# Will this change to a Trainium2 kernel pass its check?

The kernel runs 3 model parts in a row (nomic, lumina, bloom560) on the 8 cores of one Trainium2 chip. It is written with Tile and Bass and kept as a source tree under src/, which a build step joins into one file. The check builds it, runs it in the instruction-level simulator with the race detector on, and compares the outputs with a reference. The source before the change passes.

## The change

~~~diff
--- a/src/common/attention.py
+++ b/src/common/attention.py
@@ -78,8 +78,9 @@
         self.turned = self.free["low", i % 2] = pipe.mark("tensor", last)
     def copy_rows(self, i, b):
         nc, pipe = self.nc, self.pipe
-        pipe.wait("scalar", self.turned)
-        made = pipe.mark("scalar", nc.scalar.copy(b.q[64:65, b.q0 : b.q0 + b.w], self.mix[i % 2][64:65, : b.w]))
+        engine, copy = ("vector", nc.vector.tensor_copy) if self.single else ("scalar", nc.scalar.copy)
+        pipe.wait(engine, self.turned)
+        made = pipe.mark(engine, copy(b.q[64:65, b.q0 : b.q0 + b.w], self.mix[i % 2][64:65, : b.w]))
         self.ready[i] = self.free["mix", i % 2] = made
     def next_st(self):
         slot = self.n_st % 2
@@ -123,7 +124,7 @@
             self.nc.tensor.matmul(self.mix[1][:], self.consts.ident, self.consts.low[:].rearrange("p m n -> p (m n)"), start=True, stop=True)
     def run(self, blocks):
         tiles, self.waiting = self.nk // P, []
-        turn_at = lambda i: tiles // 2 if i else tiles - 3
+        turn_at = lambda i: tiles - 4 if i else tiles - 3
         plan = []
         for i in range(1, len(blocks)):
             units, last = self.score_units(i, blocks[i]), turn_at(i - 1) - 3
@@ -146,6 +147,8 @@
                 self.end(i - 1, blocks[i - 1], (0, 2, 3).index(t))
             if t == turn_at(i) + 1 and i + 1 < len(blocks):
                 self.copy_rows(i + 1, blocks[i + 1])
+            if t in (1, 3):
+                take(g)
             if g + 2 < len(steps):
                 self.scores_t(*steps[g + 2])
             add()
--- a/src/common/pipe.py
+++ b/src/common/pipe.py
@@ -13,7 +13,7 @@
         self.count[engine] += 1
         return engine, self.count[engine]
     def wait(self, engine, *marks):
-        for mark in marks:
+        for mark in (m for x in marks for m in (x if isinstance(x, list) else [x])):
             if mark is not None and self.seen[engine][mark[0]] < mark[1]:
                 getattr(self.nc, engine).wait_ge(self.sems[mark[0]], mark[1])
                 self.seen[engine][mark[0]] = mark[1]
--- a/src/lumina/ahead.py
+++ b/src/lumina/ahead.py
@@ -5,7 +5,7 @@
         self.own_mod, self.fold, self.vecs = own_mod, fold, vecs
         self.tables = tables.Tables(nc, arena, consts, nat, vecs)
     def hooks(self):
-        return {0: self._begin, 8: self._modulate, **self.tables.hooks(9), 17: self._columns, **self.fold.hooks(18)}
+        return {0: self._begin, **self.tables.hooks(4), 11: self._modulate, 17: self._columns, **self.fold.hooks(18)}
     def _begin(self):
         self.own_mod.multiply((0, 1))
         self.own_mod.load()
--- a/src/lumina/qkv.py
+++ b/src/lumina/qkv.py
@@ -3,7 +3,7 @@
 from src.lumina.config import BLOCK, COLS, HALF_CHUNKS, HEADS, TOKENS
 from src.lumina.fold import V
 TILES = ((2, "qk"), (1, "k"), (0, "q"))
-UNITS_BEHIND = {5: 1, 6: 1, 7: 1, 8: 1}
+UNITS_BEHIND = {5: 1, 6: 1, 7: 2}
 class Heads:
     def __init__(self, nc, arena, consts, x, fold, tables):
         self.nc, self.consts, self.x = nc, consts, x
@@ -85,6 +85,8 @@
         self.pv = att.mix[1][:, : 2 * COLS].rearrange("p (t n) -> p t n", t=2)
         att.n_score = 1
         for s in range(n + 3):
+            if 0 <= s - 3 < n:
+                self.place(s - 3)
             if 0 <= s - 1 < n:
                 self.norm(s - 1)
             if s < n:
@@ -93,15 +95,15 @@
                 self.rotate(s - 2)
             if 2 <= s < 2 + TOKENS // P // 2:
                 self.values(2 * (s - 2))
-            if 0 <= s - 3 < n:
-                self.place(s - 3)
-            if 0 <= s - 1 < n:
+            if s == n - 1:
                 self.apply(s - 1)
             att.free["score", 0], att.free["score", 1] = self.at("ln", n - 1), self.at("normed", n - 2)
             for _ in range(UNITS_BEHIND.get(s, 0)):
                 maxima.pop(0)()
+            if 0 <= s - 1 < n and s != n - 1:
+                self.apply(s - 1)
         for i in range(2):
-            att.free["st", i] = self.marks["home1", n - 2 + i]
+            att.free["st", i] = [self.marks[f"home{h}", n - 2 + i] for h in range(2)]
             att.free["prob", i], att.free["inv", i] = self.marks["turned", n - 1], self.marks["normed", n - 1]
         att.twins_free = self.marks["home0", n - 1]
         att.free["mix", 0], att.free["mix", 1] = self.marks["normed", n - 1], self.marks["v", TOKENS // P - 2]
--- a/src/nomic/attend.py
+++ b/src/nomic/attend.py
@@ -2,7 +2,6 @@
 from src.common.attention import Attention, Block, halves
 from src.common.kinds import ALU, BF, P
 from src.nomic.config import BLOCK, KEY_CHUNK, MAIN, QUERY_BLOCKS, REST, SCALE, SHARED_BLOCKS, TOKENS
-VALUES_BEHIND = (1, 3, 5)
 def _own_store(send, q0, w):
     n = REST if q0 < 256 else MAIN
     if q0 < 256:
@@ -32,10 +31,11 @@
     pipe.begin()
     with tc.tile_critical(name="n_att", done=pipe.done):
         att.begin()
-        for n, unit in enumerate(att.score_units(0, blocks[0])):
+        values = heads.values(att)
+        for unit in att.score_units(0, blocks[0]):
             unit()
-            if n in VALUES_BEHIND:
-                heads.values(att, VALUES_BEHIND.index(n))
+            next(values)
+        list(values)
         att.run(blocks)
         pipe.close(att.tiles() + [(v, ("tensor", "scalar")), (consts.mask, ("vector",)), *[(x, ("tensor", "vector", "scalar")) for x in q],
                                   *[(x, ("tensor", "vector")) for x in [*k, *twins[0], *twins[1]]],
--- a/src/nomic/qkv.py
+++ b/src/nomic/qkv.py
@@ -36,7 +36,7 @@
         span = slice(n0, n0 + w)
         homes = [x[0:64, span] for x in self.k] if which else [self.q[0][0:64, span], self.both[64:128, span]]
         for h, home in enumerate(homes):
-            (nc.scalar.copy if u % 2 else nc.vector.tensor_copy)(home, ps[64 * h : 64 * h + 64])
+            (nc.vector.tensor_copy if u in (2, 4) else nc.scalar.copy)(home, ps[64 * h : 64 * h + 64])
     def shared_half(self):
         nc, high = self.nc, slice(64, 128)
         for at, lo, hi, n in ((128, 256, 768, 512), (0, 0, 128, 128)):
@@ -44,16 +44,21 @@
             for i, first in enumerate((lo, hi)):
                 nc.tensor.matmul(ps[:], self.pick[high, i, high], self.both[high, first : first + n], start=i == 0, stop=i == 1)
             nc.scalar.copy(self.q[1][0:64, at : at + n], ps[:])
-    def values(self, att, g):
-        nc, pipe, t0, slot = self.nc, att.pipe, 4 * g, g % 2
-        n, ps = min(4, TILES - t0), att.mix[slot][:].rearrange("p (t n) -> p t n", n=P)
-        pipe.wait("tensor", att.free.get(("mix", slot)))
-        for t in range(n):
-            tok = slice((t0 + t) * P, (t0 + t + 1) * P)
-            last = project.accumulate(nc, ps[:, t, :], ((self.xt[:, c, tok], self.sel[2][:, c, :]) for c in range(CHUNKS)))
-        pipe.wait("scalar", pipe.mark("tensor", last))
-        nc.scalar.copy(self.v[:, t0 : t0 + n, 0, 0:64], ps[:, :n, 0:64])
-        att.free["mix", slot] = pipe.mark("scalar", nc.scalar.copy(self.v[:, t0 : t0 + n, 1, 64:128], ps[:, :n, 64:128]))
+    def values(self, att):
+        nc, pipe = self.nc, att.pipe
+        for t0 in range(0, TILES, 4):
+            slot, n = t0 // 4 % 2, min(4, TILES - t0)
+            ps = att.mix[slot][:].rearrange("p (t n) -> p t n", n=P)
+            pipe.wait("tensor", att.free.get(("mix", slot)))
+            for t in range(n):
+                tok = slice((t0 + t) * P, (t0 + t + 1) * P)
+                last = project.accumulate(nc, ps[:, t, :], ((self.xt[:, c, tok], self.sel[2][:, c, :]) for c in range(CHUNKS)))
+                if t < n - 1:
+                    yield
+            pipe.wait("scalar", pipe.mark("tensor", last))
+            nc.scalar.copy(self.v[:, t0 : t0 + n, 0, 0:64], ps[:, :n, 0:64])
+            att.free["mix", slot] = pipe.mark("scalar", nc.scalar.copy(self.v[:, t0 : t0 + n, 1, 64:128], ps[:, :n, 64:128]))
+            yield
     def run(self, tiles, raw, tables):
         nc = self.nc
         project.keep_warm(nc, self.arena, self.consts, "turn", 16, 1)
@@ -66,11 +71,14 @@
             for i in range(2):
                 nc.vector.tensor_scalar(self.pick[:, i, :], self.consts.ident, self.consts.mask[:, i : i + 1], None, ALU.mult)
         units = [(which, n) for which in (0, 1) for n in range(len(SPANS))]
+        project.keep_warm(nc, self.arena, self.consts, "turn", 20, 1)
         select(0)
         base.widen(0)
         self.project(*units[0])
         self.project(*units[1])
         select(1)
+        select(2)
+        pick()
         self.cos = base.turn(0, "tab")
         base.widen(1)
         self.project(*units[2])
@@ -84,9 +92,6 @@
                 self.project(*units[u + 4])
             if u:
                 self.place(u - 1, *units[u - 1])
-            if u == 1:
-                pick()
             if u == 3:
                 self.shared_half()
-                select(2)
 
~~~

## Review

The change moves copies between engines, reorders placement and shifts hooks in src/common/attention.py and other files. The first question is how src/common/attention.py waits on marks and frees its slots.

~~~text
$ cat -n src/common/attention.py | sed -n '1,80p'
1	from typing import Any, Callable, NamedTuple
2	from src.common.kinds import ACT, ALU, AX, BF, EXP_SET, F32, P
3	class Block(NamedTuple):
4	    q: Any
5	    k: Any
6	    v: Callable
7	    q0: int
8	    w: int
9	    top: bool
10	    store: Callable
11	    home: Any = None
12	    twin: Any = None
13	def halves(top):
14	    low, high = slice(0, 64), slice(64, 128)
15	    return (low, high) if top else (high, low)
16	class Attention:
17	    def __init__(self, arena, pipe, consts, tag, nk, chunk, scale, prob1=None):
18	        self.nc, self.pipe, self.consts, self.nk, self.chunk, self.scale = arena.nc, pipe, consts, nk, chunk, scale
19	        self.score = [arena.bank(f"score{i}", [P, 1024]) for i in range(2)]
20	        self.st = [arena.bank(f"st{i}", [P, 512]) for i in range(2)]
21	        self.mix = [arena.bank(f"mix{i}", [P, 512]) for i in range(2)]
22	        self.probs = [arena.tile(f"{tag}_prob{i}", [P, nk // P, 512], BF) for i in range(1 if prob1 else 2)]
23	        self.prob = [[tile[:, t, :] for t in range(nk // P)] for tile in self.probs] + ([prob1] if prob1 else [])
24	        self.inv = [arena.tile(f"{tag}_inv{i}", [P, 512], F32) for i in range(2)]
25	        self.single = nk == chunk
26	        self.neg = None if self.single else arena.tile(tag + "_neg", [P, 2, nk // chunk, 4], F32)
27	        self.low = arena.tile(tag + "_low", [P, 2, 4], BF)
28	        self.maxima, self.ready, self.twinned = {}, {}, {}
29	        self.twins_free = None
30	        self.free = {}
31	        self.n_score = self.n_st = 0
32	        self.stored = {}
33	    def tiles(self):
34	        all3 = ("tensor", "vector", "scalar")
35	        out = [(t, ("tensor", "vector")) for t in self.score] + [(t, ("tensor", "vector", "scalar")) for t in self.probs]
36	        out += [(t, all3) for t in self.st]
37	        out += [(t, all3) for t in self.mix] + [(t, ("vector", "scalar")) for t in self.inv]
38	        out += [] if self.single else [(self.neg, ("vector",))]
39	        return out + [(self.low, ("tensor", "vector")), (self.consts.low, ("tensor",))]
40	    def score_units(self, i, b):
41	        def unit(t, c):
42	            slot = self.n_score % 2
43	            self.n_score += 1
44	            ps = self.score[slot]
45	            self.pipe.wait("tensor", self.free.get(("score", slot)))
46	            rows, half = slice(b.q0 + t * P, b.q0 + (t + 1) * P), self.chunk // 2
47	            both = ps[:].rearrange("p (h n) -> p h n", h=2)[:, :, :half]
48	            split = i > 0
49	            if split:
50	                self.pipe.wait("tensor", self.twinned[id(b.twin)])
51	            for h in range(2):
52	                part, k0 = slice(64 * h, 64 * h + 64) if split else slice(0, P), c * self.chunk + h * half
53	                q, k = (b.twin[0], b.twin[1][part, c * half : (c + 1) * half]) if split and h else (b.q, b.k[part, k0 : k0 + half])
54	                last = self.nc.tensor.matmul(both[:, h], q[part, rows], k, start=True, stop=True)
55	            self.pipe.wait("vector", self.pipe.mark("tensor", last), self.free.get(("low", i % 2)) if self.single else None)
56	            out = self.low[:, i % 2, t : t + 1] if self.single else self.neg[:, i % 2, c, t : t + 1]
57	            best = self.nc.vector.reduce_max(out, both, AX.XY, negate=True)
58	            self.free["score", slot] = self.maxima[i] = self.pipe.mark("vector", best)
59	        return [lambda t=t, c=c: unit(t, c) for c in range(self.nk // self.chunk) for t in range(b.w // P)]
60	    def make_twin(self, b):
61	        half = self.chunk // 2
62	        q, k = (x[64:128, :] for x in b.twin)
63	        src = b.k[0:64, :].rearrange("p (c h n) -> p c h n", h=2, n=half)[:, :, 1]
64	        self.pipe.wait("vector", self.twins_free)
65	        self.nc.vector.tensor_copy(q, b.q[0:64, :])
66	        last = self.nc.vector.tensor_copy(k.rearrange("p (c n) -> p c n", n=half), src)
67	        self.twinned[id(b.twin)] = self.pipe.mark("vector", last)
68	    def rows(self, i, b):
69	        nc, pipe, n, ps = self.nc, self.pipe, b.w // P, self.mix[i % 2]
70	        low, made = self.low[:, i % 2, :n], self.maxima[i]
71	        if not self.single:
72	            neg = self.neg[:, i % 2]
73	            pipe.wait("vector", made, self.free.get(("low", i % 2)))
74	            made = pipe.mark("vector", nc.vector.tensor_tensor(low, neg[:, 0, :n], neg[:, 1, :n], ALU.min))
75	        pipe.wait("tensor", made, self.free.get(("mix", i % 2)))
76	        for t in range(n):
77	            last = nc.tensor.matmul(ps[64:65, t * P : (t + 1) * P], low[:, t : t + 1], self.consts.ident, start=True, stop=True)
78	        self.turned = self.free["low", i % 2] = pipe.mark("tensor", last)
79	    def copy_rows(self, i, b):
80	        nc, pipe = self.nc, self.pipe
~~~

Lines 40 to 79 show the score units wait on free score slots, and tiles() lists engines per tile. What do copy_rows, run and end wait on?

~~~text
$ cat -n src/common/attention.py | sed -n '79,158p'
79	    def copy_rows(self, i, b):
80	        nc, pipe = self.nc, self.pipe
81	        pipe.wait("scalar", self.turned)
82	        made = pipe.mark("scalar", nc.scalar.copy(b.q[64:65, b.q0 : b.q0 + b.w], self.mix[i % 2][64:65, : b.w]))
83	        self.ready[i] = self.free["mix", i % 2] = made
84	    def next_st(self):
85	        slot = self.n_st % 2
86	        self.n_st += 1
87	        self.pipe.wait("tensor", self.free.get(("st", slot)))
88	        return slot, self.st[slot]
89	    def scores_t(self, i, b, t):
90	        slot, ps = self.next_st()
91	        self.pipe.wait("tensor", self.ready[i])
92	        one = self.nc.tensor.matmul(ps[:, : b.w], b.k[:, t * P : (t + 1) * P], b.q[:, b.q0 : b.q0 + b.w], start=True, stop=True)
93	        self.waiting.append((slot, self.pipe.mark("tensor", one)))
94	    def step(self, i, b, t, tiles):
95	        nc, pipe, (slot, done) = self.nc, self.pipe, self.waiting.pop(0)
96	        mix, prob = self.mix[i % 2], self.prob[i % 2]
97	        pipe.wait("scalar", done, self.free.get(("prob", i % 2)) if t == 0 else None)
98	        made = pipe.mark("scalar", nc.scalar.activation(prob[t][:, : b.w], self.st[slot][:, : b.w], ACT.Exp, scale=self.scale))
99	        self.free["st", slot] = made
100	        def add():
101	            pipe.wait("tensor", made, self.free.get(("mix", i % 2)) if t == 0 else None)
102	            last = nc.tensor.matmul(mix[:, : b.w], b.v(t), prob[t][:, : b.w], start=t == 0, stop=t == tiles - 1)
103	            if t == tiles - 1:
104	                self.free["prob", i % 2] = pipe.mark("tensor", last)
105	        return add
106	    def end(self, i, b, part):
107	        nc, pipe, (good, sums) = self.nc, self.pipe, halves(b.top)
108	        mix, inv = self.mix[i % 2], self.inv[i % 2]
109	        if part == 0:
110	            pipe.wait("scalar", self.free["prob", i % 2], self.free.get(("inv", i % 2)))
111	            self.inverted = pipe.mark("scalar", nc.scalar.activation(inv[good, : b.w], mix[sums, : b.w], ACT.Ln))
112	        elif part == 1:
113	            pipe.wait("scalar", self.inverted)
114	            self.inverted = pipe.mark("scalar", nc.scalar.activation(inv[good, : b.w], inv[good, : b.w], ACT.Exp, scale=-1.0))
115	        else:
116	            pipe.wait("vector", self.inverted)
117	            last = pipe.mark("vector", b.store(nc.vector, mix[good, : b.w], inv[good, : b.w]))
118	            self.free["mix", i % 2] = self.free["inv", i % 2] = last
119	            self.stored[id(b.home)] = (b.home, last)
120	    def begin(self, warm=0):
121	        self.nc.scalar.preload_act_table_set(EXP_SET)
122	        for _ in range(warm):
123	            self.nc.tensor.matmul(self.mix[1][:], self.consts.ident, self.consts.low[:].rearrange("p m n -> p (m n)"), start=True, stop=True)
124	    def run(self, blocks):
125	        tiles, self.waiting = self.nk // P, []
126	        turn_at = lambda i: tiles // 2 if i else tiles - 3
127	        plan = []
128	        for i in range(1, len(blocks)):
129	            units, last = self.score_units(i, blocks[i]), turn_at(i - 1) - 3
130	            first = tiles if i > 1 else last + 2
131	            plan += [(tiles * (i - 1) + last - (len(units) - 1 - n) * first // len(units), unit) for n, unit in enumerate(units)]
132	            if all(b.twin is not blocks[i].twin for b in blocks[1:i]):
133	                plan.insert(max(0, len(plan) - len(units) - 2), (plan[max(0, len(plan) - len(units) - 2)][0], lambda b=blocks[i]: self.make_twin(b)))
134	        def take(g):
135	            while plan and plan[0][0] <= g:
136	                plan.pop(0)[1]()
137	        self.rows(0, blocks[0])
138	        self.copy_rows(0, blocks[0])
139	        steps = [(i, b, t) for i, b in enumerate(blocks) for t in range(tiles)]
140	        for step in steps[:2]:
141	            self.scores_t(*step)
142	        take(-1)
143	        for g, (i, b, t) in enumerate(steps):
144	            add = self.step(i, b, t, tiles)
145	            if i and t in (0, 2, 3):
146	                self.end(i - 1, blocks[i - 1], (0, 2, 3).index(t))
147	            if t == turn_at(i) + 1 and i + 1 < len(blocks):
148	                self.copy_rows(i + 1, blocks[i + 1])
149	            if g + 2 < len(steps):
150	                self.scores_t(*steps[g + 2])
151	            add()
152	            take(g)
153	            if t == turn_at(i) and i + 1 < len(blocks):
154	                self.rows(i + 1, blocks[i + 1])
155	        for part in range(3):
156	            self.end(i, b, part)
157	def bufs(make, tag, nk, chunk, first, last, probs=2):
158	    out = [make(f"{tag}_prob{i}", nk // P * 1024, first, last) for i in range(probs)]
~~~

The lines of attention.py up to 79 define the slots but not how a mark becomes a semaphore count. How do mark, wait, begin and close in src/common/pipe.py work?

~~~text
$ cat -n src/common/pipe.py | sed -n '1,60p'
1	ENGINES = ("tensor", "vector", "scalar")
2	class Pipe:
3	    def __init__(self, tc, name):
4	        self.nc = tc.nc
5	        self.sems = {e: tc.alloc_semaphore(f"{name}_{e}") for e in ENGINES}
6	        self.begin()
7	    def begin(self):
8	        self.count = dict.fromkeys(ENGINES, 0)
9	        self.seen = {e: dict.fromkeys(ENGINES, 0) for e in ENGINES}
10	        self.done = {}
11	    def mark(self, engine, inst):
12	        inst.then_inc(self.sems[engine], 1)
13	        self.count[engine] += 1
14	        return engine, self.count[engine]
15	    def wait(self, engine, *marks):
16	        for mark in marks:
17	            if mark is not None and self.seen[engine][mark[0]] < mark[1]:
18	                getattr(self.nc, engine).wait_ge(self.sems[mark[0]], mark[1])
19	                self.seen[engine][mark[0]] = mark[1]
20	    def close(self, tiles, early=()):
21	        for engine in ENGINES:
22	            mine = [tile[:] for tile, engines in tiles if engine in engines]
23	            if self.count[engine]:
24	                self.done[(self.sems[engine], self.count[engine])] = mine
25	        for tile, (engine, count) in early:
26	            self.done.setdefault((self.sems[engine], count), []).append(tile[:])
~~~

Marks in pipe.py count each engine's own marked instructions, and close() lists a tile under the final counts of the engines named with it, or under the mark given in early. Open hazards: the vector write of row 64 by copy_rows, st and score frees, and hook order. The last lines did not cover the lumina side of the change. Which marks and waits does src/lumina/qkv.py set for norm, rotate, values, place and apply?

~~~text
$ cat -n src/lumina/qkv.py | sed -n '1,80p'
1	from src.common import project
2	from src.common.kinds import ACT, ALU, BF, P
3	from src.lumina.config import BLOCK, COLS, HALF_CHUNKS, HEADS, TOKENS
4	from src.lumina.fold import V
5	TILES = ((2, "qk"), (1, "k"), (0, "q"))
6	UNITS_BEHIND = {5: 1, 6: 1, 7: 1, 8: 1}
7	class Heads:
8	    def __init__(self, nc, arena, consts, x, fold, tables):
9	        self.nc, self.consts, self.x = nc, consts, x
10	        self.tables, self.mats, self.turns = tables.base.tables, tables.mats, tables.tile
11	        self.wf, self.bias, self.bv = fold.out, fold.bias, fold.bv
12	        self.v = arena.tile("l_v", [P, TOKENS // P, HEADS, 128], BF)
13	        for h in range(HEADS):
14	            nc.gpsimd.memset(self.v[:, :, h, 0:64] if h == 1 else self.v[:, :, h, 64:128], 1.0)
15	        self.q, self.k = ([arena.tile(f"l_{key}{h}", [P, TOKENS], BF) for h in range(HEADS)] for key in "qk")
16	        for tile in self.q + self.k:
17	            nc.gpsimd.memset(tile[64:128, :], 0.0)
18	        for tile in self.k:
19	            nc.gpsimd.memset(tile[64:65, :], 1.0)
20	        self.eps = arena.eps[1e-6]
21	        self.homes = {"k": self.k[0:2], "q": self.q[0:2], "qk": (self.q[2], self.k[2])}
22	        self.units = [(at, gain, b) for at, gain in TILES for b in range(2)]
23	        self.marks = {}
24	    def at(self, what, u):
25	        return self.marks.get((what, u))
26	    def project(self, u):
27	        at, _, b = self.units[u]
28	        self.pipe.wait("tensor", self.at("normed", u - 3))
29	        out = self.ps[u % 3].rearrange("p (r n) -> p r n", n=BLOCK)
30	        for c in range(HALF_CHUNKS):
31	            last = self.nc.tensor.matmul(out, self.wf[:, c, 128 * at : 128 * at + 128], self.x[:, 4 * b : 4 * b + 4, c, :],
32	                                         start=c == 0, stop=c == HALF_CHUNKS - 1)
33	        self.pipe.wait("scalar", self.pipe.mark("tensor", last), self.at("ms", u - 2))
34	        one = self.nc.scalar.activation(self.sq[u % 2], self.ps[u % 3], ACT.Square, bias=self.bias[:, at : at + 1])
35	        self.marks["sq", u] = self.pipe.mark("scalar", one)
36	    def values(self, t0):
37	        nc, pipe, v = self.nc, self.pipe, self.v
38	        pipe.wait("tensor", self.at("v", t0 - 2))
39	        for t in range(2):
40	            pairs = [(self.x[:, t0 + t, c, :], self.wf[:, c, V]) for c in range(HALF_CHUNKS)]
41	            last = project.accumulate(nc, self.pv[:, t, :], pairs + [(self.consts.ones_b[0:1, :], self.bv[0:1, :])])
42	        pipe.wait("scalar", pipe.mark("tensor", last))
43	        parts = self.pv.rearrange("p t (h e) -> p t h e", e=64)
44	        nc.scalar.copy(v[:, t0 : t0 + 2, 0:3:2, 0:64], parts[:, :, 0:3:2, :])
45	        self.marks["v", t0] = pipe.mark("scalar", nc.scalar.copy(v[:, t0 : t0 + 2, 1, 64:128], parts[:, :, 1, :]))
46	    def norm(self, u):
47	        nc, pipe, i = self.nc, self.pipe, u % 2
48	        pipe.wait("tensor", self.marks["sq", u], self.at("ln", u - 2))
49	        self.marks["ms", u] = pipe.mark("tensor", nc.tensor.matmul(self.ms[i], self.consts.head_mean, self.sq[i], start=True, stop=True))
50	        pipe.wait("scalar", self.marks["ms", u], self.at("normed", u - 2))
51	        self.marks["ln", u] = pipe.mark("scalar", nc.scalar.activation(self.rms[i], self.ms[i], ACT.Ln, bias=self.eps))
52	        pipe.wait("scalar", self.marks["ln", u])
53	        self.marks["rms", u] = pipe.mark("scalar", nc.scalar.activation(self.rms[i], self.rms[i], ACT.Exp, scale=-0.5))
54	    def apply(self, u):
55	        nc, pipe, i = self.nc, self.pipe, u % 2
56	        pipe.wait("vector", self.marks["rms", u])
57	        at = self.units[u][0]
58	        one = nc.vector.scalar_tensor_tensor(self.nrm[i], self.ps[u % 3], self.bias[:, at : at + 1], self.rms[i], ALU.add, ALU.mult)
59	        self.marks["normed", u] = pipe.mark("vector", one)
60	    def rotate(self, u):
61	        nc, pipe, i = self.nc, self.pipe, u % 2
62	        _, gain, b = self.units[u]
63	        span = slice(512 * b, 512 * b + 512)
64	        pipe.wait("vector", self.marks["normed", u], self.at("turned", u - 2))
65	        for to, table in zip((self.a[i], self.b[i]), self.tables):
66	            one = nc.vector.tensor_tensor(to, self.nrm[i], table[:, span], ALU.mult)
67	        pipe.wait("tensor", pipe.mark("vector", one), self.at("home0", u - 2), self.at("home1", u - 2))
68	        nc.tensor.matmul(self.turn[i], self.mats[gain][0], self.a[i], start=True, stop=False)
69	        one = nc.tensor.matmul(self.turn[i], self.mats[gain][1], self.b[i], start=False, stop=True)
70	        self.marks["turned", u] = pipe.mark("tensor", one)
71	    def place(self, u):
72	        nc, pipe, i = self.nc, self.pipe, u % 2
73	        _, gain, b = self.units[u]
74	        span = slice(512 * b, 512 * b + 512)
75	        for h, (engine, copy) in enumerate((("scalar", nc.scalar.copy), ("vector", nc.vector.tensor_copy))):
76	            pipe.wait(engine, self.marks["turned", u])
77	            one = copy(self.homes[gain][h][0:64, span], self.turn[i][64 * h : 64 * h + 64])
78	            self.marks[f"home{h}", u] = pipe.mark(engine, one)
79	    def run(self, att, maxima):
80	        n, self.pipe = len(self.units), att.pipe
~~~

The first part of src/lumina/qkv.py leaves the loop that the change reorders. Which order do the stages of run and the handover of free slots have at the end of src/lumina/qkv.py?

~~~text
$ cat -n src/lumina/qkv.py | sed -n '81,140p'
81	        self.sq, self.nrm, self.a, self.b = (att.prob[0][2 * i : 2 * i + 2] for i in range(4))
82	        self.rms = [tile[:] for tile in att.inv]
83	        self.ms, self.turn = [att.score[0][:, 512 * i : 512 * i + 512] for i in range(2)], [t[:] for t in att.st]
84	        self.ps = [att.score[1][:, 0:512], att.score[1][:, 512:1024], att.mix[0][:]]
85	        self.pv = att.mix[1][:, : 2 * COLS].rearrange("p (t n) -> p t n", t=2)
86	        att.n_score = 1
87	        for s in range(n + 3):
88	            if 0 <= s - 1 < n:
89	                self.norm(s - 1)
90	            if s < n:
91	                self.project(s)
92	            if 0 <= s - 2 < n:
93	                self.rotate(s - 2)
94	            if 2 <= s < 2 + TOKENS // P // 2:
95	                self.values(2 * (s - 2))
96	            if 0 <= s - 3 < n:
97	                self.place(s - 3)
98	            if 0 <= s - 1 < n:
99	                self.apply(s - 1)
100	            att.free["score", 0], att.free["score", 1] = self.at("ln", n - 1), self.at("normed", n - 2)
101	            for _ in range(UNITS_BEHIND.get(s, 0)):
102	                maxima.pop(0)()
103	        for i in range(2):
104	            att.free["st", i] = self.marks["home1", n - 2 + i]
105	            att.free["prob", i], att.free["inv", i] = self.marks["turned", n - 1], self.marks["normed", n - 1]
106	        att.twins_free = self.marks["home0", n - 1]
107	        att.free["mix", 0], att.free["mix", 1] = self.marks["normed", n - 1], self.marks["v", TOKENS // P - 2]
108	    def tiles(self):
109	        return (
110	            [(t, ("tensor", "vector", "scalar")) for t in [*self.q, *self.k, self.x, self.wf]]
111	            + [(t, ("vector",)) for t in self.tables] + [(t, ("tensor",)) for t in (self.turns, self.bv, self.consts.ones_b)]
112	            + [(self.v, ("tensor", "scalar")), (self.bias, ("scalar", "vector")), (self.consts.eps, ("scalar",))]
113	        )
~~~

With n = 6 units in src/lumina/qkv.py, rotate of stage 7 makes tensor wait on vector behind the two earlier maxima, so the reset of the free marks at stage 7 loses nothing, and rows(0) waits for the last maximum after the reset at stage 8; the lumina tiles list names q for vector. The hook order in src/lumina/ahead.py is still open: what are the steps at hooks 0, 8, 9 and 17?

~~~text
$ cat -n src/lumina/ahead.py | sed -n '1,60p'
1	from src.lumina import modulation, tables
2	class Ahead:
3	    def __init__(self, nc, tc, arena, consts, own_mod, fold, nat, vecs):
4	        self.nc, self.tc, self.arena, self.consts = nc, tc, arena, consts
5	        self.own_mod, self.fold, self.vecs = own_mod, fold, vecs
6	        self.tables = tables.Tables(nc, arena, consts, nat, vecs)
7	    def hooks(self):
8	        return {0: self._begin, 8: self._modulate, **self.tables.hooks(9), 17: self._columns, **self.fold.hooks(18)}
9	    def _begin(self):
10	        self.own_mod.multiply((0, 1))
11	        self.own_mod.load()
12	    def _modulate(self):
13	        self.own_mod.multiply((2, 3))
14	        self.own_mod.share(self.tc, self.consts, self.vecs)
15	    def _columns(self):
16	        self.mod, scale_a, self.scale_m = modulation.columns(self.nc, self.arena, self.consts, self.own_mod.every)
17	        self.fold.begin(scale_a, *modulation.shift_low(self.nc, self.arena, self.mod))
~~~

A key given twice would lose a hook. Which keys and accesses does src/lumina/tables.py give?

~~~text
$ cat -n src/lumina/tables.py | sed -n '1,70p'
1	from src.common import rope
2	from src.common.kinds import ALU, BF, P
3	from src.lumina.config import TOKENS
4	GAINS = ("q", "k", "qk")
5	def load(arena, stream, ins):
6	    return rope.load_tables(arena, stream, "l", ins["lumina_cos"], ins["lumina_sin"], TOKENS)
7	class Tables:
8	    def __init__(self, nc, arena, consts, nat, vecs):
9	        self.nc, self.consts, self.vecs, self.mats = nc, consts, vecs, {}
10	        self.base = rope.Tables(nc, arena, consts, "l", nat, pairs=True)
11	        self.tile = arena.tile("l_turns", [P, len(GAINS), 2, P], BF)
12	    def scale(self):
13	        for i, key in enumerate(GAINS):
14	            self.mats[key] = [self.tile[:, i, j, :] for j in range(2)]
15	            for to, mat in zip(self.mats[key], (self.consts.ident, self.consts.turn_pair)):
16	                self.nc.vector.tensor_scalar(to, mat, self.vecs[key], None, ALU.mult)
17	    def hooks(self, t):
18	        steps = [lambda i=i, h=h: self.base.widen(i, h) for i in range(2) for h in range(2)]
19	        steps += [lambda i=i: self.base.turn(i) for i in range(2)] + [self.scale]
20	        return {t + n: step for n, step in enumerate(steps)}
~~~

Placement of tiles was not shown yet. How does src/common/arena.py give bytes and banks to tiles, and what decides that two may share them?

~~~text
$ cat -n src/common/arena.py | sed -n '1,80p'
1	import random
2	from typing import NamedTuple
3	from src.common.kinds import BANK, F32
4	class Buf(NamedTuple):
5	    name: str
6	    nbytes: int
7	    first: str
8	    last: str
9	class Banks(NamedTuple):
10	    first: int
11	    size: int
12	    slots: int
13	def _place(spans, key):
14	    placed, top = [], 0
15	    for name, size, lo, hi in sorted(spans, key=key):
16	        spot = 0
17	        for start, end in sorted((s, s + n) for _, s, n, l, h in placed if l <= hi and h >= lo):
18	            if start - spot >= size:
19	                break
20	            spot = max(spot, end)
21	        placed.append((name, spot, size, lo, hi))
22	        top = max(top, spot + size)
23	    return {name: spot for name, spot, *_ in placed}, top
24	def layout(bufs, stages, limit, tries=400):
25	    when = {s: i for i, s in enumerate(stages)}
26	    spans = [(b.name, -(-b.nbytes // 64) * 64, when[b.first], when[b.last]) for b in bufs]
27	    assert len({s[0] for s in spans}) == len(spans) and all(lo <= hi for _, _, lo, hi in spans)
28	    noise = random.Random(0)
29	    for n in range(tries):
30	        weight = {s[0]: 1 + (noise.random() * 2 if n else 0) for s in spans}
31	        at, top = _place(spans, lambda s: (-s[1] * (s[3] - s[2] + 1) ** (n % 3 / 2) * weight[s[0]], s))
32	        if top <= limit:
33	            return at
34	    raise AssertionError(f"the plan does not fit in {limit} bytes")
35	class Arena:
36	    def __init__(self, tc, sbuf, psum, bufs, banks, stages):
37	        self.tc, self.nc, self._sbuf, self._psum = tc, tc.nc, sbuf, psum
38	        self.at = layout(bufs, stages, tc.nc.sbuf_bytes_remaining - 1024)
39	        self.banks, self.untaken = banks, {b.name for b in bufs}
40	        self.eps = {}
41	    def tile(self, name, shape, dtype, bufs=1):
42	        self.untaken.discard(name)
43	        return self._sbuf.tile(list(shape), dtype, name=name, tag=name, bufs=bufs, offset=self.at[name])
44	    def bank(self, name, shape, dtype=F32):
45	        first, size, slots = self.banks[name]
46	        return self._psum.tile(list(shape), dtype, name=name, tag=f"{name}_{size}", bufs=slots, offset=first * BANK)
47	    def check(self):
48	        assert not self.untaken, f"planned but not used: {sorted(self.untaken)}"
~~~

Hook keys become 0, 4 to 10, 11 and 17 on. How does src/lumina/modulation.py load, multiply and share its weights?

~~~text
$ cat -n src/lumina/modulation.py | sed -n '1,80p'
1	from src.common import exchange, vectors
2	from src.common.kinds import ACT, ALU, BF, F32, P
3	from src.lumina.config import CHUNKS, DIM, MOD_COLS, SCALE_A, SCALE_M, SHIFT_A
4	def load_vectors(nc, arena, ins):
5	    gq, gk = ins["lumina_g_qn"], ins["lumina_g_kn"]
6	    return vectors.Columns(nc, arena, "l_vec", [
7	        ("cond", ins["lumina_cond"].rearrange("a d -> (a d)")), ("b_mod", ins["lumina_b_mod"]),
8	        ("q", (gq, gq)), ("k", (gk, gk)), ("qk", (gq, gk)),
9	    ])
10	class OwnPart:
11	    def __init__(self, nc, arena, stream, ins):
12	        self.nc, self.arena, self.stream = nc, arena, stream
13	        self.src = ins["lumina_w_mod"].rearrange("(c p) n -> p c n", p=P)
14	        self.parts = []
15	    def load(self):
16	        for _ in range(2):
17	            c0 = 3 * len(self.parts)
18	            w = self.arena.tile("l_wmod", [P, 3, MOD_COLS * P], BF, bufs=2)
19	            self.parts.append(self.stream.load(w, [(w[:], self.src[:, c0 : c0 + 3, :])]))
20	    def activate(self, vecs):
21	        self.cond = self.arena.tile("l_cond", [P, CHUNKS], BF)
22	        self.nc.scalar.activation(self.cond[:], vecs["cond"], ACT.Silu)
23	    def multiply(self, parts):
24	        nc = self.nc
25	        if parts[0] == 0:
26	            self.ps = self.arena.bank("mod", [P, MOD_COLS])
27	        for i in parts:
28	            for m in range(MOD_COLS):
29	                for c in range(3):
30	                    k = 3 * i + c
31	                    nc.tensor.matmul(self.ps[:, m : m + 1], self.parts[i][:, c, m * P : (m + 1) * P], self.cond[:, k : k + 1],
32	                                     start=k == m == 0, stop=k == CHUNKS - 1 and m == MOD_COLS - 1)
33	    def share(self, tc, consts, vecs):
34	        nc, arena = self.nc, self.arena
35	        mine = arena.tile("l_mymod", [P, MOD_COLS], F32)
36	        nc.vector.tensor_tensor(mine[:], self.ps[:], vecs["b_mod"], ALU.add)
37	        turned = arena.bank("mod", [MOD_COLS, P])
38	        nc.tensor.transpose(turned[:], mine[:], consts.ident_f)
39	        row = arena.tile("l_modrow", [MOD_COLS, P], F32)
40	        nc.vector.tensor_copy(row[:], turned[:])
41	        every = nc.dram_tensor("l_mod_all", [8, MOD_COLS, P], F32)
42	        exchange.all_gather(tc, every[:, :, :], row[:], "R c p -> S R c p")
43	        self.every = every.rearrange("r c p -> (r c) p")
44	def columns(nc, arena, consts, every):
45	    rows = arena.tile("l_modrows", [72, P], F32)
46	    nc.gpsimd.dma_start(out=rows[:], in_=every)
47	    ps = arena.bank("vec", [P, 72])
48	    nc.tensor.transpose(ps[:], rows[:], consts.ident_f[:72, :72])
49	    mod = arena.tile("l_mod", [P, 72], F32)
50	    nc.vector.tensor_copy(mod[:], ps[:])
51	    one = arena.tile("l_scale1", [P, 2, CHUNKS], F32)
52	    for i, at in enumerate((SCALE_A, SCALE_M)):
53	        nc.vector.tensor_scalar(one[:, i, :], mod[:, at : at + CHUNKS], 1.0, None, ALU.add)
54	    return mod, one[:, 0, :], one[:, 1, :]
55	def gate(nc, arena, every, key, at):
56	    wide = arena.tile(f"l_gate_{key}", [P, DIM], BF)
57	    nc.gpsimd.dma_start(out=wide[:], in_=every[at : at + CHUNKS, :].rearrange("c p -> (c p)").partition_broadcast(P))
58	    return wide
59	def shift_low(nc, arena, mod):
60	    low = arena.tile("l_mod0b", [P, CHUNKS], BF)
61	    nc.vector.tensor_copy(low[:], mod[:, SHIFT_A : SHIFT_A + CHUNKS])
62	    wide = arena.tile("l_mod0w", [P, CHUNKS, P], BF)
63	    nc.scalar.copy(wide[:], low[:].unsqueeze(2).to_broadcast([P, CHUNKS, P]))
64	    return low, wide
~~~

The earlier lines show the tables hooks call widen and turn. What do widen and turn in src/common/rope.py read, write and allocate, with which tags and banks?

~~~text
$ cat -n src/common/rope.py | sed -n '1,50p'
1	from src.common.kinds import ALU, BF, P
2	def load_tables(arena, stream, tag, cos, sin, tokens, queue="sync"):
3	    out = []
4	    for key, src in (("cos", cos), ("sin", sin)):
5	        nat = arena.tile(f"{tag}_{key}_nat", [P, tokens // P, 32], BF)
6	        out.append(stream.load(nat, [(nat[:], src.rearrange("(p r) e -> p r e", p=P))], queue))
7	    return out
8	class Tables:
9	    def __init__(self, nc, arena, consts, tag, nat, pairs=False):
10	        self.nc, self.arena, self.consts, self.tag, self.nat, self.pairs = nc, arena, consts, tag, nat, pairs
11	        self.near = nat[0].shape[1]
12	        self.wide = [arena.tile(f"{tag}_{key}_wide", [P, self.near, P], BF) for key in ("cos", "sin")]
13	        self.tables = [arena.tile(f"{tag}_{key}", [P, self.near * P], BF) for key in ("cos", "sin")]
14	    def widen(self, i, h=None):
15	        nc, nat, near = self.nc, self.nat[i], self.near
16	        cut = self.wide[i][:] if h is None else self.wide[i][:, :, 64 * h : 64 * h + 64]
17	        if self.pairs:
18	            dst = cut.rearrange("p t (e r) -> p t e r", r=2)
19	            nc.scalar.copy(dst, nat[:].unsqueeze(3).to_broadcast([P, near, 32, 2]))
20	        else:
21	            dst = cut.rearrange("p t (r e) -> p t r e", e=32)
22	            nc.scalar.copy(dst, nat[:].unsqueeze(2).to_broadcast([P, near, dst.shape[2], 32]))
23	    def turn(self, i, bank="vec", copy=None):
24	        home = self.tables[i][:].rearrange("q (p r) -> q p r", r=self.near)
25	        step = self.near if self.near <= 8 else self.near // 2
26	        for r0 in range(0, self.near, step):
27	            ps = self.arena.bank(bank, [P, step, P], BF)
28	            for r in range(step):
29	                self.nc.tensor.transpose(ps[:, r, :], self.wide[i][:, r0 + r, :], self.consts.ident)
30	            (copy or self.nc.vector.tensor_copy)(home[:, :, r0 : r0 + step], ps[:].rearrange("q r p -> q p r"))
31	        return self.tables[i]
32	def turn(nc, arena, consts, tag, raw, cos, sin, n):
33	    ps = arena.bank("turn", [P, n])
34	    a = arena.tile(tag + "_ta", [P, 512], BF, bufs=2)
35	    b = arena.tile(tag + "_tb", [P, 512], BF, bufs=2)
36	    nc.vector.tensor_tensor(a[:, :n], raw, cos, ALU.mult)
37	    nc.vector.tensor_tensor(b[:, :n], raw, sin, ALU.mult)
38	    nc.tensor.matmul(ps[:], consts.ident, a[:, :n], start=True, stop=False)
39	    nc.tensor.matmul(ps[:], consts.turn_half, b[:, :n], start=False, stop=True)
40	    return ps
~~~

layout() in src/common/arena.py shares bytes by first and last stage of each Buf. Which stages and banks are given in src for the n_, l_ and vec tiles the change touches?

~~~text
$ grep -rnE 'Banks\(|Buf\("(n_w|n_xt|n_pick|n_raw|l_turns|l_nat|l_cos|l_sin|l_tab|l_m|l_q|l_k)|make\(|"(turn|vec|tab|qk)"' src
src/bloom560/cache.py:16:    def make(self):
src/schedule.py:135:        cache.make()
src/banks.py:5:    "xt": Banks(0, 1, 4), "tab": Banks(6, 1, 2), "qk": Banks(2, 1, 2), "turn": Banks(4, 1, 2), "vec": Banks(6, 1, 1), "mod": Banks(7, 1, 1),
src/banks.py:6:    **{f"{key}{i}": Banks(at, 1, 1) for key, places in (("ms", (0, 1)), ("qk", (2, 3, 6, 7)), ("turn", (4, 5)))
src/banks.py:8:    "score0": Banks(0, 2, 1), "score1": Banks(2, 2, 1), "st0": Banks(4, 1, 1), "st1": Banks(5, 1, 1),
src/banks.py:9:    "mix0": Banks(6, 1, 1), "mix1": Banks(7, 1, 1),
src/banks.py:10:    "acc6": Banks(0, 2, 1), **{f"{key}{h}": Banks(at + h, 1, 1) for key, at in (("n_sum", 0), ("r_sum", 2)) for h in range(2)},
src/banks.py:11:    "turned": Banks(6, 1, 1), "turned_b": Banks(5, 1, 1),
src/banks.py:12:    "l_turned0": Banks(5, 1, 1), "l_turned1": Banks(1, 1, 1), "n_glu": Banks(4, 1, 2),
src/banks.py:13:    "r_glu0": Banks(2, 1, 1), "r_glu1": Banks(3, 1, 1), "r_glu2": Banks(4, 1, 1),
src/banks.py:14:    "mix_out0": Banks(0, 1, 1), "mix_out1": Banks(1, 1, 1), "mix_out2": Banks(2, 1, 1),
src/banks.py:15:    "acc": Banks(0, 3, 1), "acc_other": Banks(3, 3, 1), "glu": Banks(6, 1, 2), "glu2": Banks(3, 1, 1), "glu3": Banks(4, 1, 1),
src/banks.py:16:    "kt": Banks(3, 1, 2), "b_fold": Banks(5, 1, 1), "b_vec": Banks(0, 1, 1), "bq": Banks(0, 1, 1), "bv": Banks(1, 1, 1), "bs": Banks(2, 1, 1), "bn": Banks(3, 1, 1),
src/banks.py:17:    "bt": Banks(4, 1, 1), "bm": Banks(5, 1, 1), "stat": Banks(6, 1, 2),
src/common/norm.py:27:    return [make(tag + "_bn", 2 * 3 * 6 * 4, first, last), make(tag + "_mv", 2 * 32, first, last)]
src/common/norm.py:56:        *([make(tag + "_part", n * 4, first, last)] if exact else []),
src/common/norm.py:57:        make(tag + "_mean", n * 4, first, last),
src/common/norm.py:58:        make(tag + "_rstd", n * 4, first, last),
src/common/norm.py:59:        make(tag + "_cen", chunks * n * 2, first, last),
src/common/norm.py:60:        make(tag + "_gain", chunks * n * 2, first, last),
src/common/norm.py:61:        make(tag + "_sq", chunks * n * 2, first, last),
src/common/arena.py:9:class Banks(NamedTuple):
src/common/rope.py:23:    def turn(self, i, bank="vec", copy=None):
src/common/rope.py:33:    ps = arena.bank("turn", [P, n])
src/common/vectors.py:18:    def turn(self, consts, bank="vec"):
src/common/attention.py:158:    out = [make(f"{tag}_prob{i}", nk // P * 1024, first, last) for i in range(probs)]
src/common/attention.py:159:    out += [make(f"{tag}_inv{i}", 2048, first, last) for i in range(2)]
src/common/attention.py:160:    out += [] if nk == chunk else [make(tag + "_neg", 8 * (nk // chunk) * 4, first, last)]
src/common/attention.py:161:    return out + [make(tag + "_low", 16, first, last)]
src/common/glu.py:52:    return [make(tag + "_act", 2 * n * 2, first, last), make(tag + "_hid", (lag + 5) * n * 2, first, last)]
src/nomic/plan.py:7:    Buf("n_xt", CHUNKS * TOKENS * 2, "n.in", "n.att"),
src/nomic/plan.py:21:    Buf("n_pick", 2 * 128 * 2, "n.qkv", "n.qkv"),
src/nomic/qkv.py:25:        ps = self.arena.bank("qk", [P, w])
src/nomic/qkv.py:43:            ps = self.arena.bank("qk", [64, n])
src/nomic/qkv.py:59:        project.keep_warm(nc, self.arena, self.consts, "turn", 16, 1)
src/nomic/qkv.py:62:            project.keep_warm(nc, self.arena, self.consts, "turn", 4, 1)
src/nomic/qkv.py:74:        self.cos = base.turn(0, "tab")
src/nomic/qkv.py:79:        self.sin = base.turn(1, "tab")
src/lumina/tables.py:4:GAINS = ("q", "k", "qk")
src/lumina/plan.py:13:    Buf("l_mymod", MOD_COLS * 4, "n.ffn", "n.ffn"),
(55 lines in all)
~~~

widen writes the wide tiles from scalar and turn uses bank vec, Banks(6, 1, 1), while mod holds bank 7; load uses l_wmod with two slots. Which stages does src/lumina/plan.py give to the l_wmod, wide, nat, mymod and modrow tiles?

~~~text
$ cat -n src/lumina/plan.py | sed -n '1,60p'
1	from src.common import attention, glu
2	from src.common.arena import Buf
3	from src.common.norm import row_bufs
4	from src.lumina.config import BLOCK, CHUNKS, COLS, DIM, HALF_CHUNKS, HEADS, LAG, MOD_COLS, TILES, TOKENS
5	BUFS = [
6	    Buf("l_vec_rows", 256, "n.att", "n.att"),
7	    Buf("l_vec", 24 * 4, "n.att", "l.qkv"),
8	    *[Buf(f"l_{k}_nat", TILES * 32 * 2, "n.mix", "n.ffn2") for k in ("cos", "sin")],
9	    *[Buf(f"l_{k}_wide", TILES * 256, "n.ffn", "n.ffn2") for k in ("cos", "sin")],
10	    *[Buf(f"l_{k}", TOKENS * 2, "n.ffn2", "l.att") for k in ("cos", "sin")],
11	    Buf("l_cond", CHUNKS * 2, "n.mix", "n.ffn"),
12	    Buf("l_wmod", 2 * 3 * MOD_COLS * 256, "n.in", "n.ffn"),
13	    Buf("l_mymod", MOD_COLS * 4, "n.ffn", "n.ffn"),
14	    Buf("l_modrow", 512, "n.ffn", "n.ffn"),
15	    Buf("l_modrows", 512, "n.ffn", "n.rest"),
16	    Buf("l_mod", 72 * 4, "n.ffn", "l.ffn"),
17	    Buf("l_gate_a", DIM * 2, "l.qkv", "l.mix"),
18	    Buf("l_gate_m", DIM * 2, "l.mix", "l.out"),
19	    Buf("l_scale1", 2 * CHUNKS * 4, "n.in", "l.ffn"),
20	    Buf("l_mod0b", CHUNKS * 2, "n.ffn2", "n.rest"),
21	    Buf("l_mod0w", CHUNKS * 256, "n.ffn2", "n.rest"),
22	    *[Buf(f"l_w{h}", HALF_CHUNKS * 3 * COLS * 2, "n.mix", "n.rest") for h in range(2)],
23	    Buf("l_wf", HALF_CHUNKS * 3 * COLS * 2, "n.ffn2", "l.att"),
24	    Buf("l_fold", 2 * 3 * COLS * 4, "n.ffn2", "n.ffn2"),
25	    Buf("l_bqk", 3 * 4, "n.ffn", "l.att"),
26	    Buf("l_bv", COLS * 2, "n.ffn", "l.att"),
27	    Buf("l_hat", HALF_CHUNKS * BLOCK * 2, "l.in", "l.in"),
28	    Buf("l_xn", HALF_CHUNKS * BLOCK * 2, "l.in", "l.qkv"),
29	    Buf("l_xall", 8 * HALF_CHUNKS * BLOCK * 2, "n.ffn2", "l.att"),
30	    Buf("l_turns", 3 * 2 * 256, "n.ffn", "l.att"),
31	    *[Buf(f"l_{k}{h}", TOKENS * 2, "l.qkv", "l.att") for k in "qk" for h in range(HEADS)],
32	    Buf("l_kt", HEADS * TOKENS, "l.qkv", "l.att"),
33	    Buf("l_v", TILES * HEADS * 256, "n.ln2", "l.att"),
34	    *attention.bufs(Buf, "l", TOKENS, TOKENS, "l.qkv", "l.att", 1),
35	    *[Buf(f"l_send{i}", 8 * BLOCK * 2, "l.qkv", "l.mix") for i in range(3)],
36	    *[Buf(f"l_recv{i}", 8 * BLOCK * 2, "l.qkv", "l.mix") for i in range(2)],
37	    Buf("l_pair", 4 * BLOCK * 2, "l.mix", "l.mix"),
38	    Buf("l_x2", DIM * 4, "l.mix", "l.out"),
39	    Buf("l_hat2", DIM * 2, "l.mix", "l.mix"),
40	    Buf("l_h2both", 2 * CHUNKS * BLOCK * 2, "l.qkv", "l.ffn"),
41	    Buf("l_gather", 8 * DIM * 2, "l.out", "b.ffn"),
42	    Buf("l_part", DIM * 2, "l.ffn", "l.out"),
43	    Buf("l_parts", DIM * 2, "l.qkv", "l.out"),
44	    Buf("l_first", 8 * 16 * 2, "l.out", "b.in"),
45	    *glu.bufs(Buf, "l", 2 * BLOCK, LAG, "l.ffn", "l.ffn"),
46	    *row_bufs(Buf, "l_ln", "l.in", "l.mix"),
47	]
~~~

src/lumina/plan.py begins l_cos and l_sin at stage n.ffn2 and ends l_wmod and l_cond at n.ffn, so they may share bytes; hooks 8 and 9 now write l_cos and l_sin before hook 11 reads l_wmod and l_cond. Whether l_cos or l_sin lies on l_wmod was not shown. The hazard stays open and is judged unlikely. Does the changed kernel pass?

## Verdict

1. copy_rows moves to vector where single holds. Vector waits self.turned; q and mix are closed for vector. The lost scalar wait on home0 returns through the st lists, read by pipe.wait.
2. place(s-3) now precedes rotate(s-2); the turned mark that place(s-3) waits for came one stage earlier. At stage 5 apply(4) still precedes the unit. At stage 6 the unit uses score slot 0 and waits ln 5. At stage 7 rotate(5) has already made tensor wait on vector behind both earlier maxima; rows(0) waits the last.
3. Hook keys 0, 4 to 10, 11, 17 do not collide; vec is bank 6, mod bank 7.
4. Weightiest risk: hooks 8 and 9 write l_cos and l_sin (planned from n.ffn2) before hook 11 reads l_wmod and l_cond (planned to n.ffn). The layout was not printed, so this stays open; larger tiles such as l_wf and l_xall likely take those bytes.

Forecast: passes.

## The check

~~~text
tile_stack_nomic_lumina_bloom560.py: 45 modules, 1996 lines
Relative error of output 0 in the simulator: 3.917e-03
Relative error of output 1 in the simulator: 4.541e-03
Relative error of output 2 in the simulator: 6.202e-03
1 passed
~~~

## What the pass rests on

The changed kernel passed, with relative errors of 3.917e-03, 4.541e-03 and 6.202e-03. The first score products of attention overwrite the st banks that place reads from scalar and vector. Does the run fail when the st slots wait for home1 alone?

The list in att.free["st", i] makes tensor wait for home0 (scalar copy) and home1 (vector copy) of the last two units before scores_t overwrites their st bank. Before the change, ready[0] was a scalar mark behind home0, so home1 alone sufficed. Now copy_rows marks vector. Without home0 in the list, the matmuls of scores_t into st0 and st1 are not ordered after the scalar reads of units 4 and 5, and the race detector should report a data race in PSUM.

~~~diff
--- a/src/lumina/qkv.py
+++ b/src/lumina/qkv.py
@@ -103,7 +103,7 @@
             if 0 <= s - 1 < n and s != n - 1:
                 self.apply(s - 1)
         for i in range(2):
-            att.free["st", i] = [self.marks[f"home{h}", n - 2 + i] for h in range(2)]
+            att.free["st", i] = self.marks["home1", n - 2 + i]
             att.free["prob", i], att.free["inv", i] = self.marks["turned", n - 1], self.marks["normed", n - 1]
         att.twins_free = self.marks["home0", n - 1]
         att.free["mix", 0], att.free["mix", 1] = self.marks["normed", n - 1], self.marks["v", TOKENS // P - 2]
~~~

The build should succeed and the run should stop with a RaceCondition between a tensor write and a scalar read of st0 or st1, in the first score products of the lumina attention.

~~~text
tile_stack_nomic_lumina_bloom560.py: 45 modules, 1996 lines
E   concourse.bass_interp.WorkerRaceCondition: Worker process crashed during simulation: 1 (exit code 1), 2 (exit code 1), 3 (exit code 1), 4 (exit code 1), 5 (exit code 1), 6 (exit code 1), 7 (exit code 1), 8 (exit code 1)
E   Worker 1 raised bass_rust.PsumBankConflict: PSUM bank conflict (core 0): PE WRITE(st0_2926) and the earlier Activation READ(st0_2926) both use PSUM bank 4, partitions 0-31, and nothing orders them: the earlier instruction is Activation instruction #183 and engine PE is only synchronized with Activation instructions through #182. Two engines may not access one 2048-byte PSUM bank within the same 32-partition quadrant at the same time, reads included and whether or not their bytes overlap (here partitions 0-63 on Activation and 0-127 on PE): the bank is one single-ported RAM per partition and the hardware does not arbitrate. On trn2 the NEFF runs to completion and NRT reports TRAINIUM_NC_ERROR_TYPE_PSUM_COLLISION (NRT_EXEC_COMPLETED_WITH_ERR, code 1004), a colliding read can return corrupted data and a colliding Activation or DVE write is mostly dropped; measured for every pairing of a PE write, an Activation read or write and a DVE read or write in one block, clean across quadrants and across banks. Order the two with a semaphore wait, or put them on different banks. (neuron-cc's 
E   Prior Instruction I-3176 : ACT TensorCopy wait:S[DMASW1_88]>=48 out=[dt.bfloat16@l_q0_2549_set:[[1024, 64], [1, 512]]] in=[dt.float32@st0_2926_set:[[512, 64], [1, 512]]]  update:S[att_scalar]++1 layer=timed_kernel/l_att/l_qkv
E   Current Instruction I-3203 :  PE Matmult wait:S[att_vector]>=65 out=[dt.float32@st0_2926_set:[[512, 128], [1, 512]]] in=[dt.bfloat16@l_q2_2551_set:[[1024, 128], [1, 512]], dt.bfloat16@l_k2_2554_set:[[1024, 128], [1, 128]]] start_tensor_calc=True stop_tensor_calc=True tile_size=(128, 128) tile_position=(0, 0)  update:S[att_tensor]++1 layer=timed_kernel/l_att
E   Prior READ AP: PhysicalAccessPattern(ap=[[512, 64], [1, 512]], offset=0, dtype=dt.float32, dynamic_ap_info=None, memref='st0_2926', memsetref='st0_2926_set', shape_register=None, bass_ap=None)
E   Current WRITE AP: PhysicalAccessPattern(ap=[[512, 128], [1, 512]], offset=0, dtype=dt.float32, dynamic_ap_info=None, memref='st0_2926', memsetref='st0_2926_set', shape_register=None, bass_ap=None)
E   Prior Instruction Traceback:
E     File "test_sim_stack_nomic_lumina_bloom560.py", line 1161, in test_tile_stack_nomic_lumina_bloom560
E       _rtest()
E     File "test_sim_stack_nomic_lumina_bloom560.py", line 867, in test_tile_stack_nomic_lumina_bloom560
E       _ret = tile_stack_nomic_lumina_bloom560_kernel(tc, ins, outs)
E     File "src/main.py:17, in tile_stack_nomic_lumina_bloom560_kernel
E       schedule__run(tc, ins, outs)
E     File "src/schedule.py:50, in schedule__run
E       schedule___layers(nc, tc, arena, stream, consts, common_pipe__Pipe(tc, "att"), ins, outs, tiles)
E     File "src/schedule.py:125, in schedule___layers
E       recv, sent = lumina_attend__attend(nc, tc, arena, pipe, consts, heads)
E     File "src/lumina/attend.py:28, in lumina_attend__attend
E       heads.run(att, maxima)
E     File "src/lumina/qkv.py:89, in run
E       self.place(s - 3)
E     File "src/lumina/qkv.py:77, in place
E       one = copy(self.homes[gain][h][0:64, span], self.turn[i][64 * h : 64 * h + 64])
E   Current Instruction Traceback:
E     File "test_sim_stack_nomic_lumina_bloom560.py", line 1161, in test_tile_stack_nomic_lumina_bloom560
E       _rtest()
E     File "test_sim_stack_nomic_lumina_bloom560.py", line 867, in test_tile_stack_nomic_lumina_bloom560
E       _ret = tile_stack_nomic_lumina_bloom560_kernel(tc, ins, outs)
E     File "src/main.py:17, in tile_stack_nomic_lumina_bloom560_kernel
E       schedule__run(tc, ins, outs)
E     File "src/schedule.py:50, in schedule__run
E       schedule___layers(nc, tc, arena, stream, consts, common_pipe__Pipe(tc, "att"), ins, outs, tiles)
E     File "src/schedule.py:125, in schedule___layers
E       recv, sent = lumina_attend__attend(nc, tc, arena, pipe, consts, heads)
E     File "src/lumina/attend.py:31, in lumina_attend__attend
E       att.run(blocks)
E     File "src/common/attention.py:142, in run
E       self.scores_t(*step)
E     File "src/common/attention.py:93, in scores_t
E       one = self.nc.tensor.matmul(ps[:, : b.w], b.k[:, t * common_kinds__P : (t + 1) * common_kinds__P], b.q[:, b.q0 : b.q0 + b.w], start=True, stop=True)
E   (The other workers' errors are in this exception's `raised`, and on stderr.)
1 failed
~~~

## Why

In src/lumina/qkv.py, place copies one half of each st tile on scalar (home0) and the other on vector (home1). The change makes copy_rows in src/common/attention.py mark vector when single holds, so ready[0] no longer brings tensor behind the last home0 copies. The list in att.free["st", i] restores that wait, and the changed kernel passed. With home1 alone, worker 1 raised a PsumBankConflict on st0: PE was synchronized with Activation through #182, and the scalar copy was #183. The runs do not isolate the other edits.

The first write of scores_t into st0 held where tensor had waited for the scalar copy's mark or a later scalar mark, and failed where neither wait stood before it.

Read before the verdict: src/common/attention.py:1-80, src/common/attention.py:79-158, src/common/pipe.py:1-60, src/lumina/qkv.py:1-80, src/lumina/qkv.py:81-140, src/lumina/ahead.py:1-60, src/lumina/tables.py:1-70, src/common/arena.py:1-80, src/lumina/modulation.py:1-80, src/common/rope.py:1-50, src/lumina/plan.py:1-60.
